# Will this change to a Trainium2 kernel pass its check?

The kernel runs 3 model parts in a row (beit, qwen317, starcoder3) on the 8 cores of one Trainium2 chip. It is written with Tile and Bass and kept as a source tree under src/, which a build step joins into one file. The check builds it, runs it in the instruction-level simulator with the race detector on, and compares the outputs with a reference. The source before the change passes.

## The change

~~~diff
--- a/src/beit/attn.py
+++ b/src/beit/attn.py
@@ -9,7 +9,7 @@
     return (s["a_pa"], (u + 1) // 4) if u % 4 == 3 else (s["a_pd"], u + 1 - (u + 1) // 4)
 def pe(k):
     nc, s, p, pT, v = k.nc.tensor, k.sem, k.sb("b_p"), k.sb("b_pT"), k.sb("b_v")
-    clock.spin(k, 3, 6)
+    clock.spin(k, 3, 3)
     nc.wait_ge(s["l_z"], 2)
     nc.wait_ge(s["l_qe"], 3 * TILES)
     nc.wait_ge(s["l_ve"], TILES)
--- a/src/beit/ln1.py
+++ b/src/beit/ln1.py
@@ -1,13 +1,13 @@
 from src.beit import fold, load
 from src.beit.config import FT, TILES
-from src.common import clock, consts, stream
+from src.common import clock, stream
 from src.common.counts import ROOT_LN1, STAT_LN1
 from src.common.kit import ACT, ADD, MUL, SUB
 SEMS = ("l_z", "l_st", "l_hn", "l_tr", "l_ev", "l_qk", "l_v", "l_qe", "l_ve")
 def dve(k):
     nc, s = k.nc.vector, k.sem
     x, bn, mv = k.sb("b_x"), k.sb("b_bn"), k.sb("b_mv")
-    for i in range(TILES + 4):
+    for i in range(TILES + 3):
         if i < TILES:
             stream.landed(k, nc, load.X[i])
             for c in range(2):
@@ -19,15 +19,12 @@
             normalize(k, 0)
         if 2 <= i <= TILES:
             normalize(k, i - 1)
+        if i == 2:
+            fold.bias_dve(k)
         if i == 3:
-            fold.bias_dve(k)
-        if i == 4:
             fold.value_dve(k)
-        if i == TILES + 3:
-            consts.vecs_dve(k, 1)
-            consts.vecs_dve(k, 2)
-        if i >= 4:
-            n = i - 4
+        if i >= 3:
+            n = i - 3
             nc.wait_ge(s["l_v"], n + 1)
             if n == 0:
                 nc.wait_ge(s["w_d"], 5)
@@ -48,12 +45,12 @@
         if i < TILES:
             nc.wait_ge(s["stat"], STAT_LN1 + i + 1)
             nc.activation(k.sb("b_rs")[:, i : i + 1], k.sb("b_mv")[:, i, 1:2], ACT.Sqrt, bias=k.sb("eps6")[:]).then_inc(s["root"], 1)
+        if i != 1 and i <= TILES:
+            n = max(i - 1, 0)
+            nc.wait_ge(s["l_tr"], n + 1)
+            nc.activation(hT[:, :, n * 128 : (n + 1) * 128], k.bank_bf(n % 2).rearrange("p (j t) -> p j t", j=FT), ACT.Copy).then_inc(s["l_ev"], 1)
         if i == 0:
             fold.scale_act(k)
-        if 2 <= i <= TILES + 1:
-            n = i - 2
-            nc.wait_ge(s["l_tr"], n + 1)
-            nc.activation(hT[:, :, n * 128 : (n + 1) * 128], k.bank_bf(n % 2).rearrange("p (j t) -> p j t", j=FT), ACT.Copy).then_inc(s["l_ev"], 1)
         if i >= 3:
             n = i - 3
             ps, at = k.bank(4 + n % 2), slice(n * 128, (n + 1) * 128)
@@ -77,13 +74,8 @@
         if i == 0:
             fold.bias_pe(k)
             clock.spin(k, 2, 4)
-        if i == 3:
+        if i == 2:
             fold.value_pe(k)
-        if i == TILES:
-            nc.wait_ge(s["w_d"], 5)
-            consts.pe(k, 1)
-            consts.pe(k, 2)
-            clock.spin(k, 3, 4)
         if i >= 1:
             n = i - 1
             if n == 0:
--- a/src/beit/load.py
+++ b/src/beit/load.py
@@ -2,15 +2,20 @@
 from src.beit.config import ORDER, SLOT, TILES
 from src.common.consts import VECS, column
 from src.common.kit import ADD, MUL
-WQKV, BV, SMALL, TOEP, WO, WUP, WDOWN, END = 1, 8, 9, 16, 17, 19, 20, 21
-X = (0, 4, 5, 6, 7)
+WQKV, BV, TOEP, WO, WUP, SMALL, WDOWN, END = 2, 8, 9, 10, 12, 13, 20, 21
+X = (0, 1, 5, 6, 7)
 SEMS = ("b_pre", "b_ga")
 def first_loads(k):
     x, wq = k.ins["beit_x"], k.sb("b_wqkv")
     tiles = [(k.sb("b_x")[:, i, :], x[i * 128 : (i + 1) * 128, :], None) for i in range(TILES)]
     weights = [(wq[:, n, :, :], by_eight(k.ins[f"beit_w_{name}"][:, :]), None) for n, name in enumerate(("q", "k", "v"))]
-    out = tiles[:1] + weights + tiles[1:]
+    out = tiles[:2] + weights + tiles[2:]
     out.append((k.sb("b_bv")[:], k.ins["beit_b_v"][:].partition_broadcast(128), None))
+    bias = k.ins["beit_pos_bias"]
+    out.append((k.sb("b_toep")[:], bass.AP(bias[:, :].tensor, 0, [[1, 128], [1279, 2], [1, 1152]]), None))
+    wo = rows(k, "beit_w_o")
+    out += [(k.sb("b_wo")[:, j : j + 4, :], wo[:, j : j + 4, :], None) for j in (0, 4)]
+    out.append((k.sb("b_wup")[:], rows(k, "beit_w_up"), None))
     assert len(out) == SMALL
     return out
 def loads(k, pid):
@@ -19,11 +24,6 @@
     for i in ORDER:
         a = SLOT[i]
         out.append((k.sb("b_xown")[a * 16 : (a + 1) * 16, :], x[bass.ds(pid * 16 + i * 128, 16), :], None))
-    bias = k.ins["beit_pos_bias"]
-    out.append((k.sb("b_toep")[:], bass.AP(bias[:, :].tensor, 0, [[1, 128], [1279, 2], [1, 1152]]), None))
-    wo = rows(k, "beit_w_o")
-    out += [(k.sb("b_wo")[:, j : j + 4, :], wo[:, j : j + 4, :], None) for j in (0, 4)]
-    out.append((k.sb("b_wup")[:], rows(k, "beit_w_up"), None))
     out.append((k.sb("b_wdown")[:], rows(k, "beit_w_down"), (("l_qe", 3 * TILES), ("l_ve", TILES))))
     assert len(out) == END - SMALL
     return out
--- a/src/common/counts.py
+++ b/src/common/counts.py
@@ -1,4 +1,4 @@
-SEMS = ("root", "flip", "stat", "sent", "first_sent", "end1", "end2", "end3", "end4", "end5")
+SEMS = ("root", "flip", "stat", "sent", "first_sent", "end2", "end3", "end4", "end5")
 ROOT_LN1, ROOT_LN2, ROOT_QIN, ROOT_QK, ROOT_QMLP, ROOT_STAR = 0, 5, 6, 8, 10, 12
 STAT_LN1, STAT_LN2, STAT_QMLP, STAT_STAR = 0, 5, 6, 8
 
--- a/src/main.py
+++ b/src/main.py
@@ -48,21 +48,20 @@
         k.y0_all = nc.dram_tensor("y0_all", [640, 1024], BF)
         k.y1_all = nc.dram_tensor("y1_all", [256, 2048], BF)
         k.sem = sems.take(tc, LOCAL, REMOTE)
-        used = [n for n in plan.tensors if n not in (*second.FIRST_USED, *third.FIRST_USED, *fourth.FIRST_USED)]
-        end1, end2, end3, end4, end5 = (k.sem[f"end{n}"] for n in (1, 2, 3, 4, 5))
-        with tc.tile_critical(name="attention", done={(end1, 1): k.memory(used)}):
+        used = [n for n in plan.tensors if n not in (*third.FIRST_USED, *fourth.FIRST_USED)]
+        end2, end3, end4, end5 = (k.sem[f"end{n}"] for n in (2, 3, 4, 5))
+        with tc.tile_critical(name="layers", done={(end2, 1): k.memory(used), (end2, 2): [k.y0_all[:, :], k.y1_all[:, :]]}):
             first.sp(k)
+            second.sp(k)
             first.pe(k)
+            second.pe(k)
             first.act(k)
+            second.act(k)
             first.dve(k)
+            second.dve(k)
             first.pool(k)
+            second.pool(k)
         rank = nc.partition_id([mybir.EngineType.SP, mybir.EngineType.Activation])
-        with tc.tile_critical(name="hidden", done={(end2, 1): k.memory(second.USED), (end2, 2): [k.y0_all[:, :], k.y1_all[:, :]]}):
-            second.sp(k)
-            second.pe(k)
-            second.act(k)
-            second.dve(k)
-            second.pool(k)
         with tc.If(rank == 0):
             nc.sync.dma_start(out=outs[0][:, :], in_=k.y0_all[:, :], max_dma_last_dim=1024)
             nc.sync.dma_start(out=outs[1][:, :], in_=k.y1_all[:, :], max_dma_last_dim=1024)
--- a/src/qwen/load.py
+++ b/src/qwen/load.py
@@ -1,23 +1,23 @@
 from src.beit.load import END as BEIT_END, rows
 from src.common.kit import MUL
 WQ = BEIT_END
-WGU = WQ + 1
+WKV = WQ + 1
+WGU = WKV + 2
 WO = WGU + 4
-WKV = WO + 1
-WGU2 = WKV + 2
+WGU2 = WO + 1
 WDOWN = WGU2 + 2
 END = WDOWN + 6
 GATE_UP = (WGU, WGU + 1, WGU + 2, WGU + 3, WGU2, WGU2 + 1)
-SEMS = ("q_small_in",)
+SEMS = ("q_small_in", "q_gain")
 def loads(k):
     mixed, normed, handed, joined = (("a_in", 80),), (("h_in1", 16),), (("y_in1", 16), ("ss_in1", 16)), (("h2_in0", 16),)
     def projection(name, lo, n, credits):
         return k.sb("q_wqkv")[:, :, lo : lo + n], rows(k, f"qwen317_w_{name}"), credits
     def gate_up(c, n, credits):
         return k.sb("q_wgu")[:, c, :, n * 256 : (n + 1) * 256], rows(k, f"qwen317_w_{('gate', 'up')[n]}")[:, :, c * 256 : (c + 1) * 256], credits
-    out = [projection("q", 0, 256, None), gate_up(0, 0, None), gate_up(0, 1, None), gate_up(1, 0, mixed), gate_up(1, 1, mixed),
-           (k.sb("q_wo")[:], rows(k, "qwen317_w_o"), normed), projection("k", 256, 128, normed), projection("v", 384, 128, normed),
-           gate_up(2, 0, handed), gate_up(2, 1, handed)]
+    out = [projection("q", 0, 256, None), projection("k", 256, 128, None), projection("v", 384, 128, None), gate_up(0, 0, None),
+           gate_up(0, 1, mixed), gate_up(1, 0, mixed), gate_up(1, 1, mixed), (k.sb("q_wo")[:], rows(k, "qwen317_w_o"), mixed),
+           gate_up(2, 0, normed), gate_up(2, 1, normed)]
     down = rows(k, "qwen317_w_down")
     out += [(k.sb("q_wdown")[:, m, :], down[:, m, :], handed if m < 3 else joined) for m in range(6)]
     assert len(out) == END - WQ
@@ -27,11 +27,17 @@
     for n, name in enumerate(("cos", "sin")):
         k.nc.sync.dma_start(out=k.sb("q_cs")[:, :, n, :], in_=k.ins[f"qwen317_{name}"][:, :].rearrange("(a p) c -> p a c", p=128)).then_inc(s, 16)
     for n, name in enumerate(("qn", "kn")):
-        k.nc.sync.dma_start(out=k.sb("q_gn")[:, n, :], in_=k.ins[f"qwen317_g_{name}"][:].partition_broadcast(128)).then_inc(s, 16)
+        k.nc.sync.dma_start(out=k.sb("q_gnrow")[0:1, n * 128 : (n + 1) * 128], in_=k.ins[f"qwen317_g_{name}"][:].unsqueeze(0)).then_inc(s, 16)
+def gains_pe(k):
+    k.nc.tensor.wait_ge(k.sem["q_small_in"], 64)
+    k.nc.tensor.matmul(k.bank(6)[:, 0:256], k.sb("ones")[0:1, :], k.sb("q_gnrow")[0:1, :], start=True, stop=True).then_inc(k.sem["q_gain"], 1)
+def gains_dve(k):
+    k.nc.vector.wait_ge(k.sem["q_gain"], 1)
+    k.nc.vector.tensor_copy(k.sb("q_gn")[:].rearrange("p n c -> p (n c)"), k.bank(6)[:, 0:256]).then_inc(k.sem["q_gain"], 1)
 def tables_pool(k):
     nc, cs, gn, tab = k.nc.gpsimd, k.sb("q_cs"), k.sb("q_gn"), k.sb("q_tab")
     nc.wait_ge(k.sem["o_d"], 13)
-    nc.wait_ge(k.sem["q_small_in"], 64)
+    nc.wait_ge(k.sem["q_gain"], 2)
     for t in range(4):
         half = slice(0, 64) if t in (0, 3) else slice(64, 128)
         for n, heads in enumerate((slice(0, 2), slice(2, 3))):
--- a/src/qwen/plan.py
+++ b/src/qwen/plan.py
@@ -13,6 +13,7 @@
     assert end <= ACTS + 40_960
     attn3, end = stack(ACTS + 45_568, ("b_hg", (128, 2, 256), BF), ("q_mixT", (128, 2, 2, 128), BF))
     attn4, end = stack(ACTS + 49_152, ("q_tab", (128, 2, 4, 3, 64), F32))
+    gains, _ = stack(ACTS + 56_064, ("q_gnrow", (1, 256), BF))
     recv, end = stack(W1 + 35_328, ("q_recv_o", (128, 2, 2048), BF))
     assert end == W2
     recv2, _ = stack(W2, ("q_recv", (128, 2, 2048), BF))
@@ -25,5 +26,5 @@
                       *mlp.ROWS, ("r_sq", (128, 2, 256), F32), ("r_g", (128, 2, 384), F32), ("r_tok", (128, 2, 64), F32), ("r_rs", (128, 2, 16), F32),
                       ("s_mom", (128, 2, 48), F32), ("s_h", (128, 2, 384), BF))
     assert end <= ACTS + 58_880, end - ACTS
-    return weights + early + attn + attn2 + attn3 + attn4 + recv + recv2 + wide + turned + inputs + tok + part + acts
+    return weights + early + attn + attn2 + attn3 + attn4 + gains + recv + recv2 + wide + turned + inputs + tok + part + acts
 
--- a/src/sections/first.py
+++ b/src/sections/first.py
@@ -17,6 +17,9 @@
     clock.spin(k, 2, 3)
     b_ln1.pe(k)
     b_attn.pe(k)
+    consts.pe(k, 1)
+    consts.pe(k, 2)
+    q_load.gains_pe(k)
     b_oproj.pe(k)
     b_mlp.up_pe(k)
     for a in range(5):
@@ -77,9 +80,12 @@
     consts.dve(k)
     b_ln1.zeros_dve(k)
     b_ln1.dve(k)
+    b_attn.dve(k)
+    consts.vecs_dve(k, 1)
+    consts.vecs_dve(k, 2)
     consts.dve_late(k)
     b_load.small_dve(k)
-    b_attn.dve(k)
+    q_load.gains_dve(k)
     b_oproj.dve(k)
     for a in range(5):
         b_mlp.down_dve(k, a)
@@ -111,8 +117,8 @@
 def pool(k):
     consts.pool(k)
     b_fold.scale_pool(k)
+    b_attn.pool(k)
     b_oproj.residual_pool(k)
-    b_attn.pool(k)
     b_oproj.pool(k)
     q_load.tables_pool(k)
     for a in range(5):
@@ -130,10 +136,7 @@
     stream.issue(k, b_load.first_loads(k), 0)
     consts.loads(k, k.nc.sync, 1)
     consts.loads(k, k.nc.sync, 2)
+    q_load.small_sp(k)
     stream.issue(k, b_load.loads(k, k.nc.sync.partition_id()), b_load.SMALL)
-    q_load.small_sp(k)
     stream.issue(k, q_load.loads(k), b_load.END, b_load.END)
-    for name, count in (("x_o", 8), ("t_a", 9), ("x_d", 3), ("x_ed", 4), ("x_ea", 4), ("h2_in0", 16)):
-        k.nc.sync.wait_ge(k.sem[name], count)
-    k.nc.sync.nop().then_inc(k.sem["end1"], 1)
 
--- a/src/sections/second.py
+++ b/src/sections/second.py
@@ -6,9 +6,6 @@
 from src.star import mlp as s_mlp
 from src.star import norm as s_norm
 Q, S = q_mlp.M, s_mlp.M
-FIRST_USED = ("q_hx0", "q_hx1", "m_tok", "s_hx0", "s_hx1", "s_bup", "q_recv", "q_y1T", "q_y1", "m_hid", "m_silu", "s_mom", "s_t", "s_h", "s_h_all", "s_wup", "s_wdown", "s_bd", "s_res", "s_part", "s_recv", "s_xa", "s_xb", "s_xr")
-USED = (*FIRST_USED, "b_y0", "ident", "pick", "ones", "ones32", "twos32", "eps5", "eps6", "warm", "vecs2", "b_y0T", "q_recv_o", "q_h2T", "q_h2_all", "q_wgu", "q_wdown", "q_part", "q_x1T",
-        "r_sq", "r_g", "r_tok", "r_rs")
 def pe(k):
     q_mlp.up_pe(k, 0, lambda: q_oproj.sum_pe(k, 1))
     q_oproj.square_pe(k, 1)
~~~

## Review

The diff merges the attention and hidden criticals, moves loads, and adds q_gnrow at ACTS + 56_064 in src/qwen/plan.py. Which tensors lie over that offset, and how are the regions of src/qwen/plan.py laid out?

~~~text
$ cat -n src/qwen/plan.py | sed -n '1,40p'
1	from src.common import mlp
2	from src.common.arena import stack
3	from src.common.kit import BF, F32
4	from src.common.layout import ACTS, TAIL, W1, W2
5	def plan():
6	    weights, end = stack(W2, ("q_wqkv", (128, 16, 512), BF), ("q_wo", (128, 2, 2048), BF), ("q_wgu", (128, 3, 16, 512), BF), ("q_wdown", (128, 6, 2048), BF))
7	    assert end == ACTS
8	    early, end = stack(TAIL, ("q_ss", (16, 2), F32), ("q_ss_all", (128, 2), F32), ("q_cs", (128, 2, 2, 64), BF), ("q_gn", (128, 2, 128), BF))
9	    attn, end = stack(ACTS + 20_480, ("q_un", (128, 2, 512), F32), ("q_rope", (128, 4, 3, 64), F32), ("q_qk", (128, 2, 3, 128), BF), ("q_qkT", (128, 2, 3, 128), BF))
10	    assert end == ACTS + 30_720
11	    attn2, end = stack(ACTS + 34_816, ("q_junk", (128, 3, 128), BF), ("q_v", (128, 2, 128), BF), ("q_p", (128, 2, 2, 256), BF), ("q_pT", (128, 2, 4, 128), BF),
12	                       ("q_small", (128, 64), F32))
13	    assert end <= ACTS + 40_960
14	    attn3, end = stack(ACTS + 45_568, ("b_hg", (128, 2, 256), BF), ("q_mixT", (128, 2, 2, 128), BF))
15	    attn4, end = stack(ACTS + 49_152, ("q_tab", (128, 2, 4, 3, 64), F32))
16	    recv, end = stack(W1 + 35_328, ("q_recv_o", (128, 2, 2048), BF))
17	    assert end == W2
18	    recv2, _ = stack(W2, ("q_recv", (128, 2, 2048), BF))
19	    wide, _ = stack(ACTS, ("q_h_all", (128, 2, 8, 256), BF), ("q_h2_all", (128, 2, 8, 256), BF))
20	    turned = stack(ACTS + 8_192, ("q_hT0", (128, 16, 128), BF))[0] + stack(ACTS + 30_720, ("q_hT1", (128, 16, 128), BF))[0]
21	    inputs, _ = stack(ACTS + 28_672, ("q_hx0", (128, 16, 128), BF), ("q_hx1", (128, 16, 128), BF))
22	    tok, _ = stack(TAIL + 64, ("m_tok", (128, 2, 256), BF))
23	    part, _ = stack(ACTS, ("q_part", (128, 2, 2048), BF))
24	    acts, end = stack(ACTS + 40_960, ("q_x1T", (128, 2, 256), F32), ("q_h2T", (128, 2, 256), BF), ("q_y1T", (128, 2, 384), BF), ("q_y1", (128, 2, 256), BF),
25	                      *mlp.ROWS, ("r_sq", (128, 2, 256), F32), ("r_g", (128, 2, 384), F32), ("r_tok", (128, 2, 64), F32), ("r_rs", (128, 2, 16), F32),
26	                      ("s_mom", (128, 2, 48), F32), ("s_h", (128, 2, 384), BF))
27	    assert end <= ACTS + 58_880, end - ACTS
28	    return weights + early + attn + attn2 + attn3 + attn4 + recv + recv2 + wide + turned + inputs + tok + part + acts
~~~

Line 27 bounds the acts stack at ACTS + 58_880, so it may overlie q_gnrow at ACTS + 56_064; the mlp.ROWS sizes are missing and src/beit/plan.py was not shown. Which beit tensors of src/beit/plan.py, the counterpart of the plan just read, lie at ACTS + 56_064 to 56_576?

~~~text
$ cat -n src/beit/plan.py | sed -n '1,60p'
1	from src.common.arena import stack
2	from src.common.kit import BF, F32
3	from src.common.layout import ACTS, TAIL, W1
4	def plan():
5	    weights, _ = stack(W1, ("b_toep", (128, 2, 1152), BF), ("b_wqkv", (128, 3, 8, 128), BF), ("b_wo", (128, 8, 1024), BF),
6	                       ("b_wup", (128, 8, 512), BF), ("b_wdown", (128, 4, 1024), BF))
7	    folded, _ = stack(W1 + 35_328, ("b_wf", (128, 3, 8, 128), BF), ("b_bvb", (128, 128), F32), ("b_vrow", (1, 128), F32), ("b_one", (1, 128), F32),
8	                      ("b_kb", (128, 1), F32))
9	    weights2, _ = stack(ACTS + 40_960, ("b_p", (128, 3, 640), BF))
10	    packs, _ = stack(ACTS + 55_296, ("vec_rows0", (128, 128), BF), ("vec_rows1", (128, 128), BF), ("vec_rows2", (128, 128), BF))
11	    first, _ = stack(ACTS, ("b_x", (128, 5, 1024), BF), ("b_hT", (128, 8, 640), BF))
12	    attn, end = stack(ACTS + 20_480, ("b_qT", (128, 2, 640), BF), ("b_kT", (128, 640), BF), ("b_v", (128, 5, 128), BF),
13	                      ("b_pT", (128, 2, 640), BF), ("b_mix", (128, 5, 128), BF), ("b_gb", (128, 2, 8), BF), ("b_g32", (128, 8), F32))
14	    assert end <= ACTS + 30_720
15	    ring, _ = stack(ACTS + 30_720, ("b_h", (128, 5, 1024), BF))
16	    mlp, _ = stack(ACTS, ("b_h2T_all", (128, 8, 8, 80), BF), ("b_recv", (128, 5, 1024), BF), ("b_part", (128, 5, 1024), BF),
17	                   ("b_hidT", (128, 4, 640), BF), ("b_h2", (80, 1024), BF), ("b_h2T", (128, 8, 80), BF))
18	    keep, end = stack(ACTS + 40_960, ("b_x1", (80, 1024), F32), ("b_xb", (80, 1024), F32), ("b_bo", (80, 1024), BF),
19	                      ("b_lsa", (80, 1024), BF), ("b_mixo", (80, 1024), BF), ("b_mixT", (128, 8, 80), BF), ("b_bv", (128, 128), BF),
20	                      ("b_xown", (80, 1024), BF), ("b_bn", (128, 5, 2, 6), F32), ("b_mv", (128, 5, 2), F32), ("b_rs", (128, 5), F32),
21	                      ("b_nmax", (128, 10), F32), ("b_sum", (128, 10), F32), ("b_rec", (128, 10), F32), ("b_q8", (128, 1), F32),
22	                      ("b_bdl", (128, 8), F32), ("b_lsmT", (128, 8), F32), ("b_xbT", (128, 5, 8, 16), F32), ("b_y0T", (128, 5, 128), BF),
23	                      ("b_ytmp", (128, 2, 8, 16), F32), ("b_ysq", (128, 2, 128), BF), ("b_y0", (128, 5, 128), BF))
24	    assert end <= TAIL, end - ACTS
25	    return weights + weights2 + packs + folded + first + attn + ring + mlp + keep
~~~

In src/beit/plan.py b_mixT spans ACTS + 55_296 to 56_576 (1,280 bytes at 8 x 80 x 2), so it covers q_gnrow at 56_064 to 56_576; the vec_rows packs end at 56_064. Hazards named: q_gnrow against b_mixT, b_p against b_x1, bank 6 of gains_pe, the lost end1 barrier, and the order on SP. What is the order on PE, on ACT and at the start of DVE in src/sections/first.py?

~~~text
$ cat -n src/sections/first.py | sed -n '14,93p'
14	    k.nc.tensor.wait_ge(k.sem["c_pool"], 4)
15	    clock.spin(k, 3, 6)
16	    consts.pe(k, 0)
17	    clock.spin(k, 2, 3)
18	    b_ln1.pe(k)
19	    b_attn.pe(k)
20	    b_oproj.pe(k)
21	    b_mlp.up_pe(k)
22	    for a in range(5):
23	        b_mlp.down_pe(k, a)
24	        if a in (2, 3):
25	            b_tail.reduce_pe(k, a - 2)
26	        if a in (3, 4):
27	            b_tail.square_pe(k, a - 3)
28	    q_qkv.pe(k, 0, 0, 16)
29	    for a in (2, 3, 4):
30	        b_tail.reduce_pe(k, a)
31	    q_qkv.pe(k, 1, 0, 8)
32	    q_attn.turn_pe(k, 0)
33	    q_qkv.pe(k, 1, 8, 12)
34	    q_attn.scores_pe(k, 0)
35	    q_qkv.pe(k, 1, 12, 16)
36	    q_attn.weights_pe(k, 0)
37	    q_attn.mix_pe(k, 0)
38	    q_oproj.pe(k, 0, 0, 2)
39	    q_attn.turn_pe(k, 1)
40	    q_oproj.pe(k, 0, 2, 4)
41	    q_attn.scores_pe(k, 1)
42	    q_attn.weights_pe(k, 1)
43	    q_attn.mix_pe(k, 1)
44	    q_oproj.sum_pe(k, 0)
45	    q_oproj.pe(k, 1, 0, 2)
46	    q_oproj.square_pe(k, 0)
47	    q_oproj.pe(k, 1, 2, 4)
48	    for a in range(5):
49	        b_tail.rows_pe(k, a)
50	def act(k):
51	    b_load.gains(k, k.nc.scalar)
52	    consts.loads(k, k.nc.scalar, 0)
53	    b_ln1.act(k)
54	    b_attn.act(k)
55	    b_oproj.act(k)
56	    b_mlp.up_act(k)
57	    for a in range(5):
58	        b_mlp.down_act(k, a)
59	        if a in (2, 3):
60	            b_tail.square_act(k, a - 2)
61	        if a in (3, 4):
62	            b_tail.square_out(k, a - 3)
63	    k.warm("Sqrt", 5)
64	    q_qkv.root_act(k, 0)
65	    q_qkv.root_act(k, 1)
66	    q_qkv.empty_act(k, 0)
67	    q_attn.soft_act(k, 0)
68	    q_qkv.empty_act(k, 1)
69	    q_oproj.empty_act(k, 0)
70	    q_attn.soft_act(k, 1)
71	    k.warm("Sqrt", 2)
72	    q_oproj.rows_act(k, 0)
73	    q_oproj.empty_act(k, 1)
74	    for a in range(5):
75	        b_tail.rows_act(k, a)
76	def dve(k):
77	    consts.dve(k)
78	    b_ln1.zeros_dve(k)
79	    b_ln1.dve(k)
80	    consts.dve_late(k)
81	    b_load.small_dve(k)
82	    b_attn.dve(k)
83	    b_oproj.dve(k)
84	    for a in range(5):
85	        b_mlp.down_dve(k, a)
86	        if a in (2, 3):
87	            b_tail.reduce_dve(k, a - 2)
88	            b_tail.gain_dve(k, a - 2)
89	    q_qkv.order_dve(k, 0)
90	    q_qkv.order_dve(k, 1)
91	    q_qkv.root_dve(k, 0)
92	    q_qkv.root_dve(k, 1)
93	    q_qkv.rotate_dve(k, 0)
~~~

The same diff merges src/sections/second.py into the first critical with no end1 between them. What do PE, ACT and DVE start with in src/sections/second.py, and which tensors does FIRST_USED name?

~~~text
$ cat -n src/sections/second.py | sed -n '1,80p'
1	from src.beit import tail as b_tail
2	from src.common import exchange, mlp, stream
3	from src.qwen import mlp as q_mlp
4	from src.qwen import oproj as q_oproj
5	from src.star import load as s_load
6	from src.star import mlp as s_mlp
7	from src.star import norm as s_norm
8	Q, S = q_mlp.M, s_mlp.M
9	FIRST_USED = ("q_hx0", "q_hx1", "m_tok", "s_hx0", "s_hx1", "s_bup", "q_recv", "q_y1T", "q_y1", "m_hid", "m_silu", "s_mom", "s_t", "s_h", "s_h_all", "s_wup", "s_wdown", "s_bd", "s_res", "s_part", "s_recv", "s_xa", "s_xb", "s_xr")
10	USED = (*FIRST_USED, "b_y0", "ident", "pick", "ones", "ones32", "twos32", "eps5", "eps6", "warm", "vecs2", "b_y0T", "q_recv_o", "q_h2T", "q_h2_all", "q_wgu", "q_wdown", "q_part", "q_x1T",
11	        "r_sq", "r_g", "r_tok", "r_rs")
12	def pe(k):
13	    q_mlp.up_pe(k, 0, lambda: q_oproj.sum_pe(k, 1))
14	    q_oproj.square_pe(k, 1)
15	    q_mlp.up_pe(k, 1)
16	    mlp.turn_pe(k, Q, 0)
17	    q_mlp.up_pe(k, 2)
18	    mlp.turn_pe(k, Q, 1)
19	    mlp.down_pe(k, Q, 0, lambda: mlp.turn_pe(k, Q, 2))
20	    q_mlp.up_pe(k, 3)
21	    q_mlp.up_pe(k, 4)
22	    mlp.turn_pe(k, Q, 3)
23	    s_norm.sum_pe(k, 0)
24	    q_mlp.up_pe(k, 5, lambda: s_norm.total_pe(k, 0))
25	    mlp.turn_pe(k, Q, 4)
26	    mlp.down_pe(k, Q, 1, lambda: mlp.turn_pe(k, Q, 5))
27	    s_mlp.up_pe(k, 0)
28	    s_mlp.up_pe(k, 1)
29	    s_norm.rows_pe(k, 0)
30	    mlp.turn_pe(k, S, 0)
31	    s_mlp.up_pe(k, 2, lambda: s_norm.sum_pe(k, 1))
32	    mlp.turn_pe(k, S, 1)
33	    s_norm.total_pe(k, 1)
34	    mlp.down_pe(k, S, 0, lambda: mlp.turn_pe(k, S, 2))
35	    s_norm.rows_pe(k, 1)
36	def act(k):
37	    q_oproj.rows_act(k, 1)
38	    k.warm("Silu", 3)
39	    for u in (0, 1, 2):
40	        q_mlp.up_act(k, u)
41	    mlp.down_act(k, Q, 0)
42	    q_mlp.up_act(k, 3)
43	    q_mlp.up_act(k, 4)
44	    s_norm.out_act(k, 0)
45	    s_norm.root_act(k, 0)
46	    k.warm("Silu", 6)
47	    q_mlp.up_act(k, 5)
48	    mlp.down_act(k, Q, 1)
49	    s_norm.rows_act(k, 0)
50	    k.warm("Gelu_apprx_tanh", 4)
51	    for u in (0, 1):
52	        s_mlp.up_act(k, u)
53	    s_norm.out_act(k, 1)
54	    s_mlp.up_act(k, 2)
55	    s_norm.root_act(k, 1)
56	    k.warm("Gelu_apprx_tanh", 5)
57	    mlp.down_act(k, S, 0)
58	    s_norm.rows_act(k, 1)
59	def dve(k):
60	    mlp.order_dve(k, Q, 0)
61	    q_oproj.rows_dve(k, 1)
62	    q_oproj.norm_dve(k, 1)
63	    q_mlp.up_dve(k, 0)
64	    q_mlp.up_dve(k, 1)
65	    mlp.turn_dve(k, Q, 0)
66	    q_mlp.up_dve(k, 2)
67	    mlp.turn_dve(k, Q, 1)
68	    mlp.turn_dve(k, Q, 2)
69	    mlp.down_dve(k, Q, 0)
70	    mlp.order_dve(k, Q, 1)
71	    q_mlp.up_dve(k, 3)
72	    q_mlp.up_dve(k, 4)
73	    mlp.turn_dve(k, Q, 3)
74	    s_norm.out_dve(k, 0)
75	    s_norm.moments_dve(k, 0)
76	    s_norm.norm_dve(k, 0)
77	    q_mlp.up_dve(k, 5)
78	    mlp.turn_dve(k, Q, 4)
79	    mlp.turn_dve(k, Q, 5)
80	    mlp.down_dve(k, Q, 1)
~~~

The PE order ends with b_tail.rows_pe (lines 48-49 of src/sections/first.py) and ACT with b_tail.rows_act; then q_mlp.up_pe and q_oproj.rows_act follow, now without a barrier. FIRST_USED holds m_tok, m_hid, q_hx0, q_recv and others. Which banks and tensors do b_tail.rows_pe and rows_act use, with which waits?

~~~text
$ cat -n src/beit/tail.py | sed -n '1,75p'
1	from src.beit.config import EARLY, FT, ORDER, TILES
2	from src.common import exchange, rows
3	from src.common.consts import column
4	from src.common.kit import ACT, ADD, MUL
5	SEMS = ("t_p", "t_d", "t_a", "t_g", "y_sent")
6	SUM = (1, 2, 5, 6, 7)
7	REMOTE = ("y_in0", "y_in1", "ss_in0", "ss_in1", "y0_in")
8	LAND = (16, 16, 16, 32, 48)
9	def reduce_pe(k, a):
10	    nc, s = k.nc.tensor, k.sem
11	    nc.wait_ge(s[f"d_in{min(a, EARLY)}"], LAND[a] if a < EARLY else LAND[TILES - 1])
12	    if a == 2:
13	        nc.wait_ge(s["d_ed"], 4)
14	        nc.wait_ge(s["d_ea"], 4)
15	    if a == 4:
16	        nc.wait_ge(s["t_a"], 4)
17	    for j in range(FT):
18	        mm = nc.matmul(bank(k, a)[:, j * 16 : (j + 1) * 16], k.sb("b_recv")[:, a, j * 128 : (j + 1) * 128], k.sb("pick")[:, 0:16], start=True, stop=True)
19	    mm.then_inc(s["t_p"], 1)
20	def bank(k, a):
21	    return k.bank((0, 1, 6, 7, 5)[a])
22	def reduce_dve(k, a):
23	    nc, s, tmp = k.nc.vector, k.sem, k.sb("b_ytmp")[:, a % 2, :, :]
24	    nc.wait_ge(s["t_p"], SUM[a])
25	    if a >= 2:
26	        nc.wait_ge(s["t_d"], 2 * a - 2)
27	    scale = k.sb("b_lsmT")[:].unsqueeze(2).to_broadcast([128, FT, 16])
28	    nc.tensor_tensor(tmp, bank(k, a)[:, 0:128].rearrange("p (j q) -> p j q", q=16), scale, MUL).then_inc(s["t_d"], 1)
29	    nc.wait_ge(s["t_d"], 2 * a + 1)
30	    nc.tensor_tensor(k.sb("b_y0T")[:, a, :], tmp.rearrange("p j q -> p (j q)"), k.sb("b_xbT")[:, a, :, :].rearrange("p j q -> p (j q)"), ADD).then_inc(s["t_d"], 1)
31	def square_act(k, a):
32	    nc, s = k.nc.scalar, k.sem
33	    nc.wait_ge(s["t_d"], 2 * a + 2)
34	    nc.activation(k.sb("b_ysq")[:, a, :], k.sb("b_y0T")[:, a, :], ACT.Square).then_inc(s["t_a"], 1)
35	def square_pe(k, a):
36	    nc, s = k.nc.tensor, k.sem
37	    nc.wait_ge(s["t_a"], a + 1)
38	    nc.wait_ge(s["d_ea" if a else "d_ed"], 3)
39	    for j in range(FT):
40	        mm = nc.matmul(k.bank(4 + a)[0:16, 0:1], k.sb("b_ysq")[:, a, j * 16 : (j + 1) * 16], k.sb("ones")[:, 0:1], start=j == 0, stop=j == FT - 1)
41	    mm.then_inc(s["t_p"], 1)
42	def square_out(k, a):
43	    nc, s = k.nc.scalar, k.sem
44	    nc.wait_ge(s["t_p"], a + 3)
45	    nc.activation(k.sb("q_ss")[:, a : a + 1], k.bank(4 + a)[0:16, 0:1], ACT.Copy).then_inc(s["t_a"], 1)
46	def gain_dve(k, a):
47	    nc, s = k.nc.vector, k.sem
48	    nc.wait_ge(s["t_d"], 2 * a + 2)
49	    out = k.sb("b_hg")[:, a, :].rearrange("p (n c) -> p n c", n=2)
50	    for n in range(2):
51	        op = nc.tensor_tensor(rows.tiles(out[:, n, :]), rows.tiles(k.sb("b_y0T")[:, a, :]), rows.each_token(column(k, "qwen317_g_a", 8 * n, 8), 8), MUL)
52	    op.then_inc(s["t_g"], 1)
53	def early_pool(k, a):
54	    k.nc.gpsimd.wait_ge(k.sem["t_g"], a + 1)
55	    exchange.spread(k, k.sb("q_h_all")[:, a, :, :], k.sb("b_hg")[:, a, :], "R p t -> S p R t", f"y_in{a}", "y_sent")
56	def square_pool(k, a):
57	    k.nc.gpsimd.wait_ge(k.sem["t_a"], a + 3)
58	    exchange.spread(k, k.sb("q_ss_all")[:, a : a + 1], k.sb("q_ss")[:, a : a + 1], "R q c -> S (R q) c", f"ss_in{a}", "y_sent")
59	def rows_pe(k, a):
60	    nc, s = k.nc.tensor, k.sem
61	    nc.wait_ge(s["t_d"], 2 * a + 2)
62	    nc.wait_ge(s["q_un"], 2)
63	    if a >= 2:
64	        nc.wait_ge(s["t_a"], a + 3)
65	    nc.transpose(k.bank_bf(a % 2)[:, 0:128], k.sb("b_y0T")[:, a, :], k.sb("ident")[:]).then_inc(s["t_p"], 1)
66	def rows_act(k, a):
67	    nc, s = k.nc.scalar, k.sem
68	    nc.wait_ge(s["t_p"], a + 8)
69	    nc.activation(k.sb("b_y0")[:, a, :], k.bank_bf(a % 2)[:, 0:128], ACT.Copy).then_inc(s["t_a"], 1)
70	def rows_pool(k):
71	    def place(a):
72	        tile = k.y0_all[ORDER[a] * 128 : ORDER[a] * 128 + 128, :]
73	        return lambda rank: tile[16 * rank : 16 * rank + 16, :].rearrange("q (j f) -> j q f", j=FT)
74	    k.nc.gpsimd.wait_ge(k.sem["t_a"], 9)
75	    exchange.to_first(k, [(place(a), k.sb("b_y0")[:, a, :]) for a in range(TILES)], "y0_in")
~~~

The same lines 12-13 of src/sections/second.py open PE with q_mlp.up_pe(k, 0). Which banks does src/qwen/mlp.py write there, and which waits stand before the first write now that end1 is gone?

~~~text
$ cat -n src/qwen/mlp.py | sed -n '1,60p'
1	from src.common import stream
2	from src.common.kit import ACT, MUL
3	from src.common.mlp import CHUNK, CHUNKS, ordered
4	from src.qwen import load
5	from src.qwen.config import FT
6	class M:
7	    arrived, gathered, input, tiles, order = "h2_in", "q_h2_all", "q_hx", FT, 0
8	    down, down_load, part, recv = "q_wdown", load.WDOWN, "q_part", "q_recv"
9	    unit, half, first, chunks, sent = 0, 0, 0, 4, 32
10	def up_pe(k, u, halfway=None):
11	    nc, s, a, c = k.nc.tensor, k.sem, u // CHUNKS, u % CHUNKS
12	    if a == 0:
13	        stream.landed(k, nc, load.GATE_UP[2 * c])
14	        stream.landed(k, nc, load.GATE_UP[2 * c + 1])
15	    if u >= 2:
16	        nc.wait_ge(s["m_h"], u - 1)
17	    for j in range(FT):
18	        ordered(k, M, a, j)
19	        if halfway and j == FT // 2:
20	            halfway()
21	        mm = nc.matmul(k.bank(u % 2), k.sb(f"q_hx{a}")[:, j, :], k.sb("q_wgu")[:, c, j, :], start=j == 0, stop=j == FT - 1)
22	    mm.then_inc(s["m_u"], 1)
23	def up_act(k, u):
24	    nc, s = k.nc.scalar, k.sem
25	    nc.wait_ge(s["m_u"], u + 1)
26	    if u >= 2:
27	        nc.wait_ge(s["m_h"], u - 1)
28	    nc.activation(k.sb("m_silu")[:, u % 2, :], k.bank(u % 2)[:, 0:CHUNK], ACT.Silu).then_inc(s["m_s"], 1)
29	def up_dve(k, u):
30	    nc, s = k.nc.vector, k.sem
31	    nc.wait_ge(s["m_s"], u + 1)
32	    if u >= 2:
33	        nc.wait_ge(s["m_t"], u - 1)
34	    nc.tensor_tensor(k.sb("m_tok")[:, u % 2, :], k.bank(u % 2)[:, CHUNK : 2 * CHUNK], k.sb("m_silu")[:, u % 2, :], MUL).then_inc(s["m_h"], 1)
~~~

rows_pe(4) and rows_act(4) use bank 0 (4 % 2), rows_act raises t_a to 9, and src/qwen/mlp.py line 21 writes bank(0) at u = 0 after landed and ordered. Where across src is t_a waited or raised, where is end1, and where are ordered and order_dve defined?

~~~text
$ grep -rnE '"t_a"|"end1"|end1|def ordered|def order_dve|"m_order"|"m_o"|"h2_in0"|"h2_in|"o_d", 13|q_small_in|"x_o"|"y0_in"' src
src/qwen/mlp.py:7:    arrived, gathered, input, tiles, order = "h2_in", "q_h2_all", "q_hx", FT, 0
src/qwen/load.py:11:SEMS = ("q_small_in",)
src/qwen/load.py:13:    mixed, normed, handed, joined = (("a_in", 80),), (("h_in1", 16),), (("y_in1", 16), ("ss_in1", 16)), (("h2_in0", 16),)
src/qwen/load.py:26:    s = k.sem["q_small_in"]
src/qwen/load.py:34:    nc.wait_ge(k.sem["q_small_in"], 64)
src/qwen/qkv.py:8:def order_dve(k, a):
src/qwen/oproj.py:7:SEMS = ("x_o", "x_ed", "x_ea", "x_p", "x_d", "x_sq")
src/qwen/oproj.py:8:REMOTE = ("o_in0", "o_in1", "h2_in0", "h2_in1")
src/qwen/oproj.py:22:        mm.then_inc(s["x_o"], 1)
src/qwen/oproj.py:25:        k.nc.vector.wait_ge(k.sem["x_o"], 4 * a + c + 1)
src/qwen/oproj.py:29:        k.nc.scalar.wait_ge(k.sem["x_o"], 4 * a + c + 1)
src/qwen/oproj.py:72:    exchange.spread(k, k.sb("q_h2_all")[:, a, :, :], k.sb("q_h2T")[:, a, :], "R p c -> S p R c", f"h2_in{a}", "sent")
src/main.py:52:        end1, end2, end3, end4, end5 = (k.sem[f"end{n}"] for n in (1, 2, 3, 4, 5))
src/main.py:53:        with tc.tile_critical(name="attention", done={(end1, 1): k.memory(used)}):
src/sections/first.py:136:    for name, count in (("x_o", 8), ("t_a", 9), ("x_d", 3), ("x_ed", 4), ("x_ea", 4), ("h2_in0", 16)):
src/sections/first.py:138:    k.nc.sync.nop().then_inc(k.sem["end1"], 1)
src/sections/second.py:110:    exchange.first_waits(k, sp, {"y0_in": 5, "y1_in": 2})
src/common/mlp.py:4:SEMS = ("m_o", "m_u", "m_s", "m_h", "m_t", "m_e", "m_d", "m_ed", "m_ea", "p_sent")
src/common/mlp.py:8:def order_dve(k, M, a):
src/common/mlp.py:16:        nc.tensor_copy(out, src).then_inc(s["m_o"], 1)
src/common/mlp.py:17:def ordered(k, M, a, j):
src/common/mlp.py:19:        k.nc.tensor.wait_ge(k.sem["m_o"], M.order + M.tiles // 4 * a + j // 4 + 1)
src/common/counts.py:1:SEMS = ("root", "flip", "stat", "sent", "first_sent", "end1", "end2", "end3", "end4", "end5")
src/beit/tail.py:5:SEMS = ("t_p", "t_d", "t_a", "t_g", "y_sent")
src/beit/tail.py:7:REMOTE = ("y_in0", "y_in1", "ss_in0", "ss_in1", "y0_in")
src/beit/tail.py:16:        nc.wait_ge(s["t_a"], 4)
src/beit/tail.py:34:    nc.activation(k.sb("b_ysq")[:, a, :], k.sb("b_y0T")[:, a, :], ACT.Square).then_inc(s["t_a"], 1)
src/beit/tail.py:37:    nc.wait_ge(s["t_a"], a + 1)
src/beit/tail.py:45:    nc.activation(k.sb("q_ss")[:, a : a + 1], k.bank(4 + a)[0:16, 0:1], ACT.Copy).then_inc(s["t_a"], 1)
src/beit/tail.py:57:    k.nc.gpsimd.wait_ge(k.sem["t_a"], a + 3)
src/beit/tail.py:64:        nc.wait_ge(s["t_a"], a + 3)
src/beit/tail.py:69:    nc.activation(k.sb("b_y0")[:, a, :], k.bank_bf(a % 2)[:, 0:128], ACT.Copy).then_inc(s["t_a"], 1)
src/beit/tail.py:74:    k.nc.gpsimd.wait_ge(k.sem["t_a"], 9)
src/beit/tail.py:75:    exchange.to_first(k, [(place(a), k.sb("b_y0")[:, a, :]) for a in range(TILES)], "y0_in")
src/star/norm.py:28:def order_dve(k, a):
src/star/load.py:15:        out.append((k.sb("s_wup")[:, 0:LAST, at], up[:, 0:LAST, at], (("u_m", 4), ("h2_in0", 16))))
src/star/load.py:17:    out.append((k.sb("s_bup")[0:1, :], k.ins["starcoder3_b_up"][:].unsqueeze(0), (("m_o", 8),)))
~~~

The import at line 3 of src/qwen/mlp.py points to src/common/mlp.py for ordered. Which semaphores do ordered and order_dve wait for before the matmul of u = 0 on bank 0?

~~~text
$ cat -n src/common/mlp.py | sed -n '1,70p'
1	from src.common import exchange, stream
2	from src.common.kit import ACT, BF
3	CHUNKS, CHUNK = 3, 256
4	SEMS = ("m_o", "m_u", "m_s", "m_h", "m_t", "m_e", "m_d", "m_ed", "m_ea", "p_sent")
5	REMOTE = ("p_in0", "p_in1", "p_in2", "p_in3", "p_last")
6	ROWS = [("m_hid", (128, 2, 6, 128), BF), ("m_silu", (128, 2, CHUNK), BF)]
7	FIRST_BANK = 2
8	def order_dve(k, M, a):
9	    nc, s = k.nc.vector, k.sem
10	    nc.wait_ge(s[f"{M.arrived}{a}"], exchange.LANDED)
11	    if M.half and a:
12	        nc.wait_ge(s["p_sent"], M.sent)
13	    for g in range(M.tiles // 4):
14	        out = k.sb(f"{M.input}{a}")[:, 4 * g : 4 * g + 4, :].rearrange("p j (r q) -> p r j q", q=16)
15	        src = k.sb(M.gathered)[:, a, :, 64 * g : 64 * g + 64].rearrange("p r (j q) -> p r j q", q=16)
16	        nc.tensor_copy(out, src).then_inc(s["m_o"], 1)
17	def ordered(k, M, a, j):
18	    if j % 4 == 0:
19	        k.nc.tensor.wait_ge(k.sem["m_o"], M.order + M.tiles // 4 * a + j // 4 + 1)
20	def turn_pe(k, M, u):
21	    nc, s, n, a = k.nc.tensor, k.sem, M.unit + u, u // CHUNKS
22	    nc.wait_ge(s["m_h"], n + 1)
23	    nc.wait_ge(s["m_e"], n)
24	    if u % CHUNKS == 0:
25	        nc.wait_ge(s["m_ed"], (M.first + M.chunks * a) // 2)
26	    for m in range(2):
27	        t = nc.transpose(k.bank_bf(4)[:, m * 128 : (m + 1) * 128], k.sb("m_tok")[:, n % 2, m * 128 : (m + 1) * 128], k.sb("ident")[:])
28	    t.then_inc(s["m_t"], 1)
29	def turn_dve(k, M, u):
30	    nc, s, n, a, c = k.nc.vector, k.sem, M.unit + u, u // CHUNKS, u % CHUNKS
31	    nc.wait_ge(s["m_t"], n + 1)
32	    if c == 0 and M.half:
33	        nc.wait_ge(s["m_d"], M.before * (a + 1))
34	    nc.tensor_copy(k.sb("m_hid")[:, a, 2 * c : 2 * c + 2, :], k.bank_bf(4)[:, 0:CHUNK].rearrange("p (m t) -> p m t", m=2)).then_inc(s["m_e"], 1)
35	def down_pe(k, M, a, last_turn):
36	    nc, s = k.nc.tensor, k.sem
37	    for c in range(M.chunks):
38	        n = M.first + M.chunks * a + c
39	        if c >= 4:
40	            nc.wait_ge(s["m_ea" if c % 2 else "m_ed"], (n - 4) // 2 + 1)
41	        elif c == 0 and n:
42	            nc.wait_ge(s["m_ed"], n // 2)
43	            nc.wait_ge(s["m_ea"], n // 2)
44	        for m in range(6):
45	            if c == 0 and a == 0:
46	                stream.landed(k, nc, M.down_load + m)
47	            if c == 0 and m == 0:
48	                nc.wait_ge(s["m_e"], M.unit + CHUNKS * a + 2)
49	            if c == 0 and m == 4:
50	                last_turn()
51	                nc.wait_ge(s["m_e"], M.unit + CHUNKS * (a + 1))
52	            bank = FIRST_BANK if c == 0 else 4 + c % 4
53	            mm = nc.matmul(k.bank(bank), k.sb("m_hid")[:, a, m, :], k.sb(M.down)[:, m, c * 512 : (c + 1) * 512], start=m == 0, stop=m == 5)
54	        mm.then_inc(s["m_d"], 1)
55	def down_dve(k, M, a):
56	    empty(k, k.nc.vector, M, a, 0)
57	def down_act(k, M, a):
58	    empty(k, k.nc.scalar, M, a, 1)
59	def empty(k, engine, M, a, odd):
60	    s = k.sem
61	    if M.sent:
62	        engine.wait_ge(s["p_sent"], M.sent)
63	    for c in range(odd, M.chunks, 2):
64	        engine.wait_ge(s["m_d"], M.first + M.chunks * a + c + 1)
65	        out, ps = k.sb(M.part)[:, a, c * 512 : (c + 1) * 512], k.bank(4 + c % 4 if c else FIRST_BANK)
66	        if odd:
67	            engine.activation(out, ps, ACT.Copy).then_inc(s["m_ea"], 1)
68	        else:
69	            engine.tensor_copy(out, ps).then_inc(s["m_ed"], 1)
70	def down_pool_in_two(k, M, a):
~~~

The halfway call at line 13 of src/sections/second.py and the waits x_o, x_d, x_ed, x_ea in the removed lines of src/sections/first.py point to the oproj stage of src/qwen/oproj.py. What does it put in the chain that leads to h2_in0, and in which banks?

~~~text
$ cat -n src/qwen/oproj.py | sed -n '1,80p'
1	from src.common import exchange, rows, stream
2	from src.common.consts import column
3	from src.common.counts import ROOT_QMLP, STAT_QMLP
4	from src.common.kit import ACT, ADD, FREE, MUL
5	from src.qwen import load
6	from src.qwen.config import D, FT
7	SEMS = ("x_o", "x_ed", "x_ea", "x_p", "x_d", "x_sq")
8	REMOTE = ("o_in0", "o_in1", "h2_in0", "h2_in1")
9	def pe(k, a, c0=0, c1=4):
10	    nc, s = k.nc.tensor, k.sem
11	    if a == 0 and c0 == 0:
12	        stream.landed(k, nc, load.WO)
13	    nc.wait_ge(s["q_me"], a + 1)
14	    if a:
15	        nc.wait_ge(s["x_ed"], 2)
16	        nc.wait_ge(s["x_ea"], 2)
17	    for c in range(c0, c1):
18	        if a == 0 and c < 2:
19	            nc.wait_ge(s["q_pe"], 1)
20	        for g in range(2):
21	            mm = nc.matmul(k.bank(4 + c), k.sb("q_mixT")[:, a, g, :], k.sb("q_wo")[:, g, c * 512 : (c + 1) * 512], start=g == 0, stop=g == 1)
22	        mm.then_inc(s["x_o"], 1)
23	def empty_dve(k, a):
24	    for c in (0, 2):
25	        k.nc.vector.wait_ge(k.sem["x_o"], 4 * a + c + 1)
26	        k.nc.vector.tensor_copy(k.sb("q_part")[:, a, c * 512 : (c + 1) * 512], k.bank(4 + c)).then_inc(k.sem["x_ed"], 1)
27	def empty_act(k, a):
28	    for c in (1, 3):
29	        k.nc.scalar.wait_ge(k.sem["x_o"], 4 * a + c + 1)
30	        k.nc.scalar.activation(k.sb("q_part")[:, a, c * 512 : (c + 1) * 512], k.bank(4 + c), ACT.Copy).then_inc(k.sem["x_ea"], 1)
31	def empty_pool(k, a):
32	    nc, s = k.nc.gpsimd, k.sem
33	    nc.wait_ge(s["x_ed"], 2 * a + 2)
34	    nc.wait_ge(s["x_ea"], 2 * a + 2)
35	    exchange.scatter(k, k.sb("q_recv_o")[:, a, :], k.sb("q_part")[:, a, :], "R (S q) c -> S (R q) c", f"o_in{a}", "p_sent")
36	def sum_pe(k, a):
37	    nc, s = k.nc.tensor, k.sem
38	    nc.wait_ge(s[f"o_in{a}"], exchange.LANDED)
39	    if a == 0:
40	        nc.wait_ge(s["q_ex"], 4)
41	    else:
42	        nc.wait_ge(s["root"], ROOT_QMLP + 1)
43	    rows.add_up(k, k.bank(3), k.sb("q_recv_o")[:, a, :], FT).then_inc(s["x_p"], 1)
44	def square_pe(k, a):
45	    nc, s = k.nc.tensor, k.sem
46	    nc.wait_ge(s["stat"], STAT_QMLP + a + 1)
47	    nc.matmul(k.bank(3)[:, 256:272], k.sb("ones32")[:].to_broadcast([128, 128]), k.sb("r_tok")[:, a, 0:16], start=True, stop=True).then_inc(s["x_p"], 1)
48	def rows_dve(k, a):
49	    nc, s, x1 = k.nc.vector, k.sem, k.sb("q_x1T")[:, a, :]
50	    nc.wait_ge(s["x_p"], 2 * a + 1)
51	    y0 = k.sb("b_y0T")[:, a, :].unsqueeze(1).to_broadcast([128, 2, 128])
52	    nc.tensor_tensor(x1.rearrange("p (n c) -> p n c", n=2), k.bank(3)[:, 0:256].rearrange("p (n c) -> p n c", n=2), y0, ADD).then_inc(s["x_d"], 1)
53	    nc.wait_ge(s["x_d"], 3 * a + 1)
54	    gain = rows.each_token(column(k, "qwen317_g_m", 0, FT), FT)
55	    nc.tensor_tensor(rows.tiles(k.sb("r_g")[:, a, 0:256]), rows.tiles(x1), gain, MUL).then_inc(s["x_d"], 1)
56	    nc.wait_ge(s["x_sq"], a + 1)
57	    nc.tensor_reduce(k.sb("r_tok")[:, a, 0:16], rows.by_token(k.sb("r_sq")[:, a, :]), axis=FREE, op=ADD).then_inc(s["stat"], 1)
58	def rows_act(k, a):
59	    nc, s = k.nc.scalar, k.sem
60	    nc.wait_ge(s["x_d"], 3 * a + 1)
61	    nc.activation(k.sb("r_sq")[:, a, :], k.sb("q_x1T")[:, a, :], ACT.Square).then_inc(s["x_sq"], 1)
62	    nc.wait_ge(s["x_p"], 2 * a + 2)
63	    nc.activation(k.sb("r_rs")[:, a, :], k.bank(3)[:, 256:272], ACT.Sqrt, bias=k.sb("eps6")[:], scale=1.0 / D).then_inc(s["root"], 1)
64	def norm_dve(k, a):
65	    nc, s, rs = k.nc.vector, k.sem, k.sb("r_rs")[:, a, :]
66	    nc.wait_ge(s["root"], ROOT_QMLP + a + 1)
67	    nc.reciprocal(rs, rs).then_inc(s["flip"], 1)
68	    nc.wait_ge(s["flip"], ROOT_QMLP + a + 1)
69	    nc.tensor_tensor(rows.tiles(k.sb("q_h2T")[:, a, :]), rows.tiles(k.sb("r_g")[:, a, 0:256]), rows.each_tile(rs, FT), MUL).then_inc(s["x_d"], 1)
70	def norm_pool(k, a):
71	    k.nc.gpsimd.wait_ge(k.sem["x_d"], 3 * a + 3)
72	    exchange.spread(k, k.sb("q_h2_all")[:, a, :, :], k.sb("q_h2T")[:, a, :], "R p c -> S p R c", f"h2_in{a}", "sent")
~~~

For u = 0 ordered waits for m_o 1, raised after h2_in0 by order_dve; h2_in0 follows norm_pool(0), and the grep shows t_a 9 waited only in src/beit/tail.py line 74 and the removed src/sections/first.py line 136. Does the pool order in src/sections/first.py put rows_pool, which waits t_a 9, before norm_pool(0)?

~~~text
$ cat -n src/sections/first.py | sed -n '89,139p'
89	    q_qkv.order_dve(k, 0)
90	    q_qkv.order_dve(k, 1)
91	    q_qkv.root_dve(k, 0)
92	    q_qkv.root_dve(k, 1)
93	    q_qkv.rotate_dve(k, 0)
94	    q_attn.turn_dve(k, 0)
95	    q_attn.soft_dve(k, 0)
96	    for a in (2, 3, 4):
97	        b_tail.reduce_dve(k, a)
98	    q_attn.norm_dve(k, 0)
99	    q_attn.weights_dve(k, 0)
100	    q_attn.mix_dve(k, 0)
101	    q_qkv.rotate_dve(k, 1)
102	    q_oproj.empty_dve(k, 0)
103	    q_attn.turn_dve(k, 1)
104	    q_attn.soft_dve(k, 1)
105	    q_attn.norm_dve(k, 1)
106	    q_attn.weights_dve(k, 1)
107	    q_attn.mix_dve(k, 1)
108	    q_oproj.rows_dve(k, 0)
109	    q_oproj.norm_dve(k, 0)
110	    q_oproj.empty_dve(k, 1)
111	def pool(k):
112	    consts.pool(k)
113	    b_fold.scale_pool(k)
114	    b_oproj.residual_pool(k)
115	    b_attn.pool(k)
116	    b_oproj.pool(k)
117	    q_load.tables_pool(k)
118	    for a in range(5):
119	        b_mlp.down_pool(k, a)
120	        if a in (2, 3):
121	            b_tail.early_pool(k, a - 2)
122	        if a in (3, 4):
123	            b_tail.square_pool(k, a - 3)
124	    q_qkv.value_pool(k, 0)
125	    q_qkv.value_pool(k, 1)
126	    q_oproj.empty_pool(k, 0)
127	    q_oproj.norm_pool(k, 0)
128	    q_oproj.empty_pool(k, 1)
129	def sp(k):
130	    stream.issue(k, b_load.first_loads(k), 0)
131	    consts.loads(k, k.nc.sync, 1)
132	    consts.loads(k, k.nc.sync, 2)
133	    stream.issue(k, b_load.loads(k, k.nc.sync.partition_id()), b_load.SMALL)
134	    q_load.small_sp(k)
135	    stream.issue(k, q_load.loads(k), b_load.END, b_load.END)
136	    for name, count in (("x_o", 8), ("t_a", 9), ("x_d", 3), ("x_ed", 4), ("x_ea", 4), ("h2_in0", 16)):
137	        k.nc.sync.wait_ge(k.sem[name], count)
138	    k.nc.sync.nop().then_inc(k.sem["end1"], 1)
~~~

Pool line 127 has norm_pool(0) with no t_a wait from rows_pool before it, and rows_pool is absent there, so no printed wait orders rows_act(4) before up_pe(0): the bank 0 hazard is open. Still open is a block in the reordered LN1. Do the shifted stages of src/beit/ln1.py leave a cycle between DVE, ACT and PE?

~~~text
$ cat -n src/beit/ln1.py | sed -n '8,87p'
8	    nc, s = k.nc.vector, k.sem
9	    x, bn, mv = k.sb("b_x"), k.sb("b_bn"), k.sb("b_mv")
10	    for i in range(TILES + 4):
11	        if i < TILES:
12	            stream.landed(k, nc, load.X[i])
13	            for c in range(2):
14	                nc.bn_stats(out=bn[:, i, c, :], in_=x[:, i, c * 512 : (c + 1) * 512]).then_inc(s["l_st"], 1)
15	            nc.wait_ge(s["l_st"], 2 * i + 2)
16	            nc.bn_aggr(out=mv[:, i, :], in_=bn[:, i, :, :]).then_inc(s["stat"], 1)
17	        if i == 0:
18	            fold.first_dve(k)
19	            normalize(k, 0)
20	        if 2 <= i <= TILES:
21	            normalize(k, i - 1)
22	        if i == 3:
23	            fold.bias_dve(k)
24	        if i == 4:
25	            fold.value_dve(k)
26	        if i == TILES + 3:
27	            consts.vecs_dve(k, 1)
28	            consts.vecs_dve(k, 2)
29	        if i >= 4:
30	            n = i - 4
31	            nc.wait_ge(s["l_v"], n + 1)
32	            if n == 0:
33	                nc.wait_ge(s["w_d"], 5)
34	            nc.tensor_tensor(k.sb("b_v")[:, n, :], k.bank(6 + n % 2)[:, 0:128], k.sb("b_bvb")[:], ADD).then_inc(s["l_ve"], 1)
35	def normalize(k, n):
36	    nc, s, rs = k.nc.vector, k.sem, k.sb("b_rs")[:, n : n + 1]
37	    nc.wait_ge(s["root"], ROOT_LN1 + n + 1)
38	    nc.reciprocal(rs, rs).then_inc(s["flip"], 1)
39	    nc.wait_ge(s["flip"], ROOT_LN1 + n + 1)
40	    nc.tensor_scalar(k.sb("b_h")[:, n, :], k.sb("b_x")[:, n, :], k.sb("b_mv")[:, n, 0:1], rs, SUB, MUL).then_inc(s["l_hn"], 1)
41	def zeros_dve(k):
42	    for head in range(2):
43	        other = slice(64 - head * 64, 128 - head * 64)
44	        k.nc.vector.memset(k.sb("b_qT")[other, head, :], 0.0).then_inc(k.sem["l_z"], 1)
45	def act(k):
46	    nc, s, hT = k.nc.scalar, k.sem, k.sb("b_hT")
47	    for i in range(TILES + 3):
48	        if i < TILES:
49	            nc.wait_ge(s["stat"], STAT_LN1 + i + 1)
50	            nc.activation(k.sb("b_rs")[:, i : i + 1], k.sb("b_mv")[:, i, 1:2], ACT.Sqrt, bias=k.sb("eps6")[:]).then_inc(s["root"], 1)
51	        if i == 0:
52	            fold.scale_act(k)
53	        if 2 <= i <= TILES + 1:
54	            n = i - 2
55	            nc.wait_ge(s["l_tr"], n + 1)
56	            nc.activation(hT[:, :, n * 128 : (n + 1) * 128], k.bank_bf(n % 2).rearrange("p (j t) -> p j t", j=FT), ACT.Copy).then_inc(s["l_ev"], 1)
57	        if i >= 3:
58	            n = i - 3
59	            ps, at = k.bank(4 + n % 2), slice(n * 128, (n + 1) * 128)
60	            nc.wait_ge(s["l_qk"], 2 * n + 2)
61	            if n == 0:
62	                nc.wait_ge(s["w_d"], 3)
63	            for head in range(2):
64	                own = slice(head * 64, head * 64 + 64)
65	                nc.activation(k.sb("b_qT")[own, head, at], ps[own, 0:128], ACT.Identity, bias=k.sb("b_q8")[own], scale=0.125).then_inc(s["l_qe"], 1)
66	            nc.activation(k.sb("b_kT")[:, at], ps[:, 128:256], ACT.Identity, bias=k.sb("b_kb")[:]).then_inc(s["l_qe"], 1)
67	def pe(k):
68	    nc, s, h, hT, w = k.nc.tensor, k.sem, k.sb("b_h"), k.sb("b_hT"), k.sb("b_wf")
69	    for i in range(TILES + 1):
70	        if i < TILES:
71	            nc.wait_ge(s["l_hn"], i + 1)
72	            if i >= 2:
73	                nc.wait_ge(s["l_ev"], i - 1)
74	            for j in range(FT):
75	                t = nc.transpose(k.bank_bf(i % 2)[:, j * 128 : (j + 1) * 128], h[:, i, j::FT], k.sb("ident")[:])
76	            t.then_inc(s["l_tr"], 1)
77	        if i == 0:
78	            fold.bias_pe(k)
79	            clock.spin(k, 2, 4)
80	        if i == 3:
81	            fold.value_pe(k)
82	        if i == TILES:
83	            nc.wait_ge(s["w_d"], 5)
84	            consts.pe(k, 1)
85	            consts.pe(k, 2)
86	            clock.spin(k, 3, 4)
87	        if i >= 1:
~~~

The diff moves bias, value and vecs work whose banks and tensors are not yet shown, and puts q_gnrow under b_mixT. Who writes b_mixT in src/beit and src/common, and what do consts and fold wait for?

~~~text
$ grep -rnE 'b_mixT|k\.bank\([67]\)|"w_d"|"w_p"|"c_[a-z]+"|q_gn"|def (scale|bias|value|vecs|residual)_|"b_x1"|"b_ga"|"o_d"' src
src/qwen/plan.py:8:    early, end = stack(TAIL, ("q_ss", (16, 2), F32), ("q_ss_all", (128, 2), F32), ("q_cs", (128, 2, 2, 64), BF), ("q_gn", (128, 2, 128), BF))
src/qwen/load.py:30:        k.nc.sync.dma_start(out=k.sb("q_gn")[:, n, :], in_=k.ins[f"qwen317_g_{name}"][:].partition_broadcast(128)).then_inc(s, 16)
src/qwen/load.py:32:    nc, cs, gn, tab = k.nc.gpsimd, k.sb("q_cs"), k.sb("q_gn"), k.sb("q_tab")
src/qwen/load.py:33:    nc.wait_ge(k.sem["o_d"], 13)
src/qwen/qkv.py:50:def value_pool(k, a):
src/sections/first.py:14:    k.nc.tensor.wait_ge(k.sem["c_pool"], 4)
src/common/consts.py:9:SEMS = ("c_pool", "c_d", "c_v0", "c_v1", "c_v2", "c_p")
src/common/consts.py:32:    nc, s = k.nc.gpsimd, k.sem["c_pool"]
src/common/consts.py:43:        nc.memset(k.sb(name)[:], value).then_inc(s["c_d"], 1)
src/common/consts.py:46:def vecs_dve(k, p):
src/common/consts.py:47:    k.nc.vector.wait_ge(k.sem["c_p"], 3 if p else 1)
src/common/consts.py:48:    k.nc.vector.tensor_copy(k.sb(f"vecs{p}")[:], turned(k, p)).then_inc(k.sem["c_d"], 1)
src/common/consts.py:51:    nc.wait_ge(s["c_pool"], 4)
src/common/consts.py:52:    nc.tensor_copy(k.sb("ident32")[:], ident[:]).then_inc(s["c_d"], 1)
src/common/consts.py:54:        nc.tensor_reduce(k.sb("pick")[:], ident[:].rearrange("p (r q) -> p q r", q=16), axis=FREE, op=ADD).then_inc(s["c_d"], 1)
src/common/consts.py:55:    nc.wait_ge(s["c_d"], 11)
src/common/consts.py:56:    nc.tensor_copy(k.sb("spread")[:, 112:128], k.sb("pick")[:]).then_inc(s["c_d"], 1)
src/common/consts.py:59:    nc.wait_ge(s["c_pool"], 4)
src/common/consts.py:61:    nc.transpose(turned(k, p), k.sb(f"vec_rows{p}")[0:n, :], k.sb("ident")[0:n, 0:n]).then_inc(s["c_p"], 1)
src/beit/mlp.py:18:            nc.wait_ge(s["o_d"], RESIDUAL + 2 * TILES)
src/beit/attn.py:33:            mm = nc.matmul(k.bank(7)[:, 0:64], pT[:, u % 2, c * 128 : (c + 1) * 128], v[:, c, head : head + 64], start=c == 0, stop=c == TILES - 1)
src/beit/attn.py:77:            nc.activation(k.sb("b_mix")[:, n // 2, n % 2 * 64 : n % 2 * 64 + 64], k.bank(7)[:, 0:64], ACT.Copy,
src/beit/plan.py:18:    keep, end = stack(ACTS + 40_960, ("b_x1", (80, 1024), F32), ("b_xb", (80, 1024), F32), ("b_bo", (80, 1024), BF),
src/beit/plan.py:19:                      ("b_lsa", (80, 1024), BF), ("b_mixo", (80, 1024), BF), ("b_mixT", (128, 8, 80), BF), ("b_bv", (128, 128), BF),
src/beit/fold.py:6:SEMS = ("w_pool", "w_act", "w_b", "w_d")
src/beit/fold.py:11:def scale_pool(k):
src/beit/fold.py:13:    nc.wait_ge(s["w_d"], 1)
src/beit/fold.py:18:def scale_act(k):
src/beit/fold.py:20:    nc.wait_ge(s["w_d"], 1)
src/beit/fold.py:24:def bias_pe(k):
src/beit/fold.py:26:    nc.wait_ge(s["w_d"], 1)
src/beit/fold.py:35:def value_pe(k):
src/beit/fold.py:37:    nc.wait_ge(s["w_d"], 4)
src/beit/fold.py:41:    nc.wait_ge(s["b_ga"], 32)
src/beit/fold.py:43:    nc.tensor_copy(k.sb("b_g32")[:], k.sb("b_gb")[:, 0, :]).then_inc(s["w_d"], 1)
src/beit/fold.py:44:def bias_dve(k):
src/beit/fold.py:48:    nc.wait_ge(s["c_d"], VECS[0])
src/beit/fold.py:49:    nc.tensor_scalar(k.sb("b_q8")[:], k.bank(3)[:, 0:1], column(k, "beit_b_q", 0), 0.125, ADD, MUL).then_inc(s["w_d"], 1)
src/beit/fold.py:50:    nc.tensor_scalar(k.sb("b_kb")[:], k.bank(3)[:, 1:2], column(k, "beit_b_k", 0), 0.0, ADD, ADD).then_inc(s["w_d"], 1)
src/beit/fold.py:51:    nc.tensor_copy(k.sb("b_vrow")[0:1, :], k.bank(3)[0:1, 128:256]).then_inc(s["w_d"], 1)
(72 lines in all)
~~~

The last lines of src/beit/ln1.py showed no cycle in the waits that were printed. The grep was cut at 40 of 72 lines and showed no writer of b_mixT, so q_gnrow stays open. Bank 0 between b_tail.rows_act(4) and q_mlp.up_pe(0) weighs most. Does the check report a data race?

## Verdict

1. The change joins the first two criticals and removes the end1 barrier, with the SP waits of src/sections/first.py lines 136-138, among them t_a 9.
2. src/beit/tail.py line 65 transposes a = 4 into bank 0, and line 69 reads bank 0 on ACT; that last read raises t_a to 9 (4 earlier plus 5).
3. PE then runs q_mlp.up_pe(0), which writes bank 0 (src/qwen/mlp.py line 21). The waits before its first matmul are the landed gate and up weights and m_o 1; the m_h wait starts at u = 2. The m_o chain is order_dve, h2_in0, norm_pool(0), norm_dve(0), q_oproj.rows_act(0), and that last step stands before b_tail.rows_act on ACT. norm_pool(0) has no t_a 9 before it (pool lines 124-128). Hence nothing read orders ACT's read before PE's write. Previously end1 did.
4. LN1 in src/beit/ln1.py: normalize(0) runs in DVE turn 0 and each later normalize(n) in turn n + 1, one turn after tile n is landed, and value_dve at i = 3 follows normalize(2), which transposes and value_pe at PE i = 2 need. In the printed waits no cycle was found; the tail of pe was not read.
5. Open: q_gnrow at ACTS + 56_064 to 56_576 lies under b_mixT (55_296 to 56_576), whose writer was not printed; b_p over b_x1 with the moved residual_pool; bank 6 of gains_pe; the SP queue and new load credits; the other FIRST_USED tensors. These weigh less.
6. The likely result is a race on bank 0.

Forecast: data race.

## The check

~~~text
tile_stack_beit_qwen317_starcoder3.py: 37 modules, 1739 lines
E   concourse.bass_interp.WorkerRaceCondition: Worker process crashed during simulation: 1 (exit code 1), 2 (exit code 1), 3 (exit code 1), 4 (exit code 1), 5 (exit code 1), 6 (exit code 1), 7 (exit code 1), 8 (exit code 1)
E   Worker 1 raised bass_rust.PsumBankConflict: PSUM bank conflict (core 0): PE WRITE(psum_all) and the earlier Activation READ(psum_all) both use PSUM bank 0, partitions 0-31, and nothing orders them: the earlier instruction is Activation instruction #110 and engine PE is only synchronized with Activation instructions through #108. Two engines may not access one 2048-byte PSUM bank within the same 32-partition quadrant at the same time, reads included and whether or not their bytes overlap (here partitions 0-127 on Activation and 0-127 on PE): the bank is one single-ported RAM per partition and the hardware does not arbitrate. On trn2 the NEFF runs to completion and NRT reports TRAINIUM_NC_ERROR_TYPE_PSUM_COLLISION (NRT_EXEC_COMPLETED_WITH_ERR, code 1004), a colliding read can return corrupted data and a colliding Activation or DVE write is mostly dropped; measured for every pairing of a PE write, an Activation read or write and a DVE read or write in one block, clean across quadrants and across banks. Order the two with a semaphore wait, or put them on different banks. (neuron-cc's
E   Prior Instruction I-2153 : ACT Activation wait:S[t_p]>=12 out=[dt.bfloat16@timed_kernel/b_y0_161_set+512:[[640, 128], [1, 128]]] in=[dt.bfloat16@psum_all_set:[[8192, 128], [1, 128]], 0, 1, 0] func=ActivationFunctionType.Copy  update:S[t_a]++1 layer=timed_kernel
E   Current Instruction I-1487 :  PE Matmult wait:S[m_o]>=1 out=[dt.float32@psum_all_set:[[4096, 128], [1, 512]]] in=[dt.bfloat16@timed_kernel/q_wgu_164_set:[[24576, 128], [1, 512]], dt.bfloat16@timed_kernel/q_hx0_189_set:[[2048, 128], [1, 128]]] start_tensor_calc=True stop_tensor_calc=False tile_size=(128, 128) tile_position=(0, 0)  layer=timed_kernel
E   Prior READ AP: PhysicalAccessPattern(ap=[[8192, 128], [1, 128]], offset=0, dtype=dt.bfloat16, dynamic_ap_info=None, memref='psum_all', memsetref='psum_all_set', shape_register=None, bass_ap=None)
E   Current WRITE AP: PhysicalAccessPattern(ap=[[4096, 128], [1, 512]], offset=0, dtype=dt.float32, dynamic_ap_info=None, memref='psum_all', memsetref='psum_all_set', shape_register=None, bass_ap=None)
E   Prior Instruction Traceback:
E     File "test_sim_stack_beit_qwen317_starcoder3.py", line 1161, in test_tile_stack_beit_qwen317_starcoder3
E       _rtest()
E     File "test_sim_stack_beit_qwen317_starcoder3.py", line 867, in test_tile_stack_beit_qwen317_starcoder3
E       _ret = tile_stack_beit_qwen317_starcoder3_kernel(tc, ins, outs)
E     File "src/main.py:58, in tile_stack_beit_qwen317_starcoder3_kernel
E       sections_first__act(k)
E     File "src/sections/first.py:78, in sections_first__act
E       beit_tail__rows_act(k, a)
E     File "src/beit/tail.py:69, in beit_tail__rows_act
E       nc.activation(k.sb("b_y0")[:, a, :], k.bank_bf(a % 2)[:, 0:128], common_kit__ACT.Copy).then_inc(s["t_a"], 1)
E   Current Instruction Traceback:
E     File "test_sim_stack_beit_qwen317_starcoder3.py", line 1161, in test_tile_stack_beit_qwen317_starcoder3
E       _rtest()
E     File "test_sim_stack_beit_qwen317_starcoder3.py", line 867, in test_tile_stack_beit_qwen317_starcoder3
E       _ret = tile_stack_beit_qwen317_starcoder3_kernel(tc, ins, outs)
E     File "src/main.py:57, in tile_stack_beit_qwen317_starcoder3_kernel
E       sections_second__pe(k)
E     File "src/sections/second.py:10, in sections_second__pe
E       qwen_mlp__up_pe(k, 0, lambda: qwen_oproj__sum_pe(k, 1))
E     File "src/qwen/mlp.py:21, in qwen_mlp__up_pe
E       mm = nc.matmul(k.bank(u % 2), k.sb(f"q_hx{a}")[:, j, :], k.sb("q_wgu")[:, c, j, :], start=j == 0, stop=j == qwen_config__FT - 1)
E   (The other workers' errors are in this exception's `raised`, and on stderr.)
1 failed
~~~

## Finding the cause

The run answered the question on bank 0: the detector names the ACT copy at src/beit/tail.py line 69 and the PE matmul at src/qwen/mlp.py line 21, unordered. The wait for t_a 9 left with end1. Does a PE wait for t_a 9 ahead of up_pe(0) in src/sections/second.py order the two and let the check pass?

The message names a PSUM bank conflict on bank 0: the PE matmul of q_mlp.up_pe(0) at src/qwen/mlp.py line 21 against the earlier ACT read of b_tail.rows_act at src/beit/tail.py line 69. The ACT instruction waits for t_p 12, so it is a = 4, in bank 4 % 2 = 0. PE transposed into that bank as its last work in first.pe and goes straight on to up_pe(0), whose m_o wait reaches ACT last in q_oproj.rows_act(0), which stands ahead of b_tail.rows_act. Before the change SP waited for t_a 9, which that read raises, and then raised end1, which the done= of the first critical listed. The change joined the two criticals in src/main.py and removed these waits from src/sections/first.py.

~~~diff
--- a/src/sections/second.py
+++ b/src/sections/second.py
@@ -7,6 +7,7 @@
 from src.star import norm as s_norm
 Q, S = q_mlp.M, s_mlp.M
 def pe(k):
+    k.nc.tensor.wait_ge(k.sem["t_a"], 9)
     q_mlp.up_pe(k, 0, lambda: q_oproj.sum_pe(k, 1))
     q_oproj.square_pe(k, 1)
     q_mlp.up_pe(k, 1)
~~~

The bank 0 conflict should go away, because t_a reaches 9 only after the last ACT copy of rows_act, which depends on nothing that PE does after rows_pe(4). No deadlock is expected. The check likely passes, though the open hazards from the joined criticals and q_gnrow were not closed by lines read.

~~~text
tile_stack_beit_qwen317_starcoder3.py: 37 modules, 1740 lines
Relative error of output 0 in the simulator: 3.366e-03
Relative error of output 1 in the simulator: 4.791e-03
Relative error of output 2 in the simulator: 5.373e-03
1 passed
~~~

## Why

The change joined the first two criticals in src/main.py and removed from src/sections/first.py the SP waits, t_a 9 among them, that preceded the raise of end1. PE then went from b_tail.rows_pe to q_mlp.up_pe(0), whose matmul at src/qwen/mlp.py line 21 writes PSUM bank 0. The ACT copy of rows_act for a = 4, at src/beit/tail.py line 69, reads that bank, and the check reported a PsumBankConflict between the two with nothing ordering them. With one PE wait for t_a 9 before up_pe(0) in src/sections/second.py and the rest of the change kept, the check passed. In these runs the kernel held where the first bank 0 matmul of up_pe came behind t_a 9, through end1 or a direct PE wait, and failed where neither stood.

Read before the verdict: src/qwen/plan.py:1-40, src/beit/plan.py:1-60, src/sections/first.py:14-93, src/sections/second.py:1-80, src/beit/tail.py:1-75, src/qwen/mlp.py:1-60, src/common/mlp.py:1-70, src/qwen/oproj.py:1-80, src/sections/first.py:89-139, src/beit/ln1.py:8-87.
